# Will this change to a Trainium2 kernel pass its check?

The kernel runs 3 model parts in a row (whispd, granmoe, helium) on the 8 cores of one Trainium2 chip. It is written with Tile and Bass and kept as a source tree under src/, which a build step joins into one file. The check builds it, runs it in the instruction-level simulator with the race detector on, and compares the outputs with a reference. The source before the change passes.

## The change

~~~diff
--- a/src/granmoe/combine.py
+++ b/src/granmoe/combine.py
@@ -9,10 +9,11 @@
         wait(k, k.dve, ("moe.y", n + 1), ("moe.eighth", 2))
         cols = slice(512 * n, 512 * n + 512)
         k.dve.scalar_tensor_tensor(out=t.part_m[:, cols], in0=k.ps[n][:, :], scalar=FACTOR, in1=t.eighth[:, cols], op0=MUL, op1=ADD).then_inc(k.sem("moe.part"), 1)
-def helium_rows(k):
+def scatter_helium(k):
+    wait(k, k.pool, ("moe.part", 2))
+    exchange.scatter(k, "x2_in", k.t.x2_in[:], k.t.part_m[1:49:2, :], "R (S i) c -> S (R i) c")
+def gather_helium(k):
     t = k.t
-    wait(k, k.pool, ("moe.part", 2))
-    exchange.scatter(k, "x2_in", t.x2_in[:], t.part_m[1:49:2, :], "R (S i) c -> S (R i) c")
     exchange.landed(k, k.pe, "x2_in")
     wait(k, k.pe, ("moe.part", 2))
     for n in (0, 1):
--- a/src/granmoe/experts.py
+++ b/src/granmoe/experts.py
@@ -47,7 +47,7 @@
         last = chain(k.pe, k.ps[n][:, :], [(t.hidden_t[:, e % 2, c, :], getattr(t, f"wd{e}")[:, c, 512 * n : 512 * n + 512]) for c in range(4)], opens=e == 0)
         if e == EXPERTS - 1:
             last.then_inc(k.sem("moe.y"), 1)
-def emit(k, index, between):
+def emit(k, index):
     order = tokens.ORDER
     products(k, 0, order, index)
     hidden(k, 0)
@@ -56,7 +56,6 @@
         turned(k, e - 1)
         products(k, e, order[5:], index)
         hidden(k, e)
-        between(e)
         down(k, e - 1, index)
     turned(k, EXPERTS - 1)
     down(k, EXPERTS - 1, index)
--- a/src/granmoe/loads.py
+++ b/src/granmoe/loads.py
@@ -4,8 +4,8 @@
     gain = k.ins["granmoe_g_m"]
     rows = [(k.t.moe_gain_in[:, s : s + n], gain[f : f + 128 * n].rearrange("(p c) -> p c", c=n)) for s, f, n in BLOCKS]
     return rows + [(k.t.gates[:], k.ins["granmoe_gates"][:, :])]
-GATES = {(1, "wu"): [("heads2", 32), ("heads2.left", 32)], (2, "wu"): [("y0", 48)]}
-TRICKLE = ((1, "wg"), (2, "wg"))
+GATES = {(1, "wu"): [("heads2", 32), ("heads2.left", 32)], (2, "wg"): [("y0", 48)]}
+TRICKLE = ((1, "wg"),)
 def weights(k):
     out = []
     for e in range(EXPERTS):
@@ -19,5 +19,5 @@
         rows, step = k.ins["granmoe_w_down"][e].rearrange("(p c) n -> p c n", c=4), 1 if (e, "wd") in TRICKLE else 4
         for c in range(0, 4, step):
             out.append(Load(f"wd{e}.{c}", getattr(k.t, f"wd{e}")[:, c : c + step, :], rows[:, c : c + step, :], (), step == 1))
-    return out[:-1], out[-1:]
+    return out
 
--- a/src/helium/loads.py
+++ b/src/helium/loads.py
@@ -12,12 +12,12 @@
     wqkv = t.wqkv[:].rearrange("p (h c) n -> p h c n", h=2)
     proj = lambda name: k.ins["helium_w_" + name].rearrange("(h p c) n -> p h c n", h=2, c=8)
     cache = lambda name: k.ins[f"helium_{name}_past"].rearrange("b o s e -> s (b o) e")
-    early, out = [], []
+    out = []
     for name, lo, hi in (("q", 0, 256), ("k", 256, 384), ("v", 384, 512)):
         for h in range(2):
-            early.append(Load(f"w{name}_h.{h}", wqkv[:, h, :, lo:hi], proj(name)[:, h], READ))
+            out.append(Load(f"w{name}_h.{h}", wqkv[:, h, :, lo:hi], proj(name)[:, h], READ))
     out.append(Load("k_cache", t.k_cache[:], cache("k"), READ))
     out.append(Load("v_cache", t.v_cache[:], cache("v"), READ))
     out.append(Load("woh", t.woh[:], k.ins["helium_w_o"].rearrange("(p j) n -> p j n", j=16), READ))
-    return early, out
+    return out
 
--- a/src/schedule.py
+++ b/src/schedule.py
@@ -9,8 +9,7 @@
 from src.helium import tokens as helium_tokens
 from src.whispd import biases, cross_attn, cross_kv, cross_q, handover, loads, mlp, norms, out_proj, qkv, self_attn
 def emit(k):
-    (experts_weights, last_down), (projections, rest) = granmoe_loads.weights(k), helium_loads.weights(k)
-    every = loads.weights(k) + experts_weights + projections + last_down + rest
+    every = loads.weights(k) + granmoe_loads.weights(k) + helium_loads.weights(k)
     index = {load.name: i for i, load in enumerate(every)}
     enter(k, every)
     whispd(k, index)
@@ -94,14 +93,19 @@
     granmoe_tokens.factor(k)
     tables.silu(k)
     granmoe_tokens.eighth(k)
-    experts.emit(k, index, between=lambda e: [fold.chunk(k, c, index) for c in range(4 * e - 4, 4 * e) if e < 3])
+    experts.emit(k, index)
     combine.part(k)
 def helium(k, index):
     tables.logs(k)
     warm.spin(k, 20, bank=3)
-    combine.helium_rows(k)
+    combine.scatter_helium(k)
     for n in range(3):
         cache.keys(k, n, index)
+    for c in range(4):
+        fold.chunk(k, c, index)
+    combine.gather_helium(k)
+    for c in range(4, 8):
+        fold.chunk(k, c, index)
     warm.spin(k, 20, bank=4)
     helium_tokens.emit(k)
     combine.scattered(k)
~~~

## Review

The diff moves fold.chunk from the experts' between hook to the helium stage and reorders the loads list that schedule.py passes to enter. Where in src/ are Load, TRICKLE, GATES and enter defined, and where is fold.chunk called?

~~~text
$ grep -rnE 'fold|Load\b|READ\b|TRICKLE|GATES|def enter|def stream|woh|wo_f|\bindex\[|def wait|def chain' src
src/schedule.py:6:from src.helium import attend, cache, fold, output
src/schedule.py:20:def enter(k, every):
src/schedule.py:78:    consts.emit_folds(k)
src/schedule.py:97:    experts.emit(k, index, between=lambda e: [fold.chunk(k, c, index) for c in range(4 * e - 4, 4 * e) if e < 3])
src/common/stream.py:1:RING, TRICKLE = 8, 3
src/common/stream.py:2:class Load:
src/common/stream.py:13:        ahead = i - (TRICKLE if load.trickle else RING)
src/common/stream.py:20:    complete(k, engine, index[name])
src/common/order.py:1:def wait(k, engine, *conditions):
src/common/consts.py:25:def emit_folds(k):
src/common/consts.py:28:        for out, rows, n in ((t.fold24, 96, 24), (t.fold16, 128, 16), (t.fold3, 24, 3)):
src/common/plan.py:9:    ("fold24", [96, 24], BF16),
src/common/plan.py:10:    ("fold16", [128, 16], BF16),
src/common/plan.py:11:    ("fold3", [24, 3], BF16),
src/common/matmul.py:1:def chain(pe, out, pairs, opens=False):
src/whispd/handover.py:5:OWN, READ = 24, 128
src/whispd/handover.py:24:        chain(k.pe, k.ps[2 + bank][0:OWN, 0 : hi - lo], [(t.fold24[:], t.slices[:, lo:hi])], opens=True).then_inc(k.sem("hand.pe"), 1)
src/whispd/handover.py:30:    exchange.to_all(k, "y0", _cut(k, t.y0, 0, READ))
src/whispd/handover.py:31:    exchange.to_root(k, "y0_rest", _cut(k, t.y0_rest, READ, 192))
src/whispd/loads.py:1:from src.common.stream import Load
src/whispd/loads.py:22:    return [Load(f"{dst}.{i}", w[:, n * i : n * i + n, :], src[:, n * i : n * i + n, :], after if i == 0 else (), trickle) for i in range(pieces)]
src/whispd/loads.py:26:    mem = [Load(f"mem.{a}", k.t.mem[:, a:b, :], mem[:, a:b, :]) for a, b in ((0, 1), (1, 3), (3, 6))]
src/whispd/loads.py:29:        Load("x", k.t.x[:], k.ins["whispd_x"].rearrange("(p r) d -> r p d", p=2)),
src/whispd/loads.py:41:        *[Load(f"wdown.{i}", k.t.wdown[:, 3 * i : 3 * i + 3, :], down[:, 3 * i : 3 * i + 3, :], heads if i == 0 else ()) for i in range(2)],
src/granmoe/experts.py:9:from src.granmoe.loads import TRICKLE
src/granmoe/experts.py:11:    return slot // 2 * 2 if (e, matrix) in TRICKLE else (0, 0, 2, 2, 2, 2, 6, 6)[slot]
src/granmoe/experts.py:43:    for c in range(4) if (e, "wd") in TRICKLE else (0,):
src/granmoe/loads.py:1:from src.common.stream import Load
src/granmoe/loads.py:7:GATES = {(1, "wu"): [("heads2", 32), ("heads2.left", 32)], (2, "wu"): [("y0", 48)]}
src/granmoe/loads.py:8:TRICKLE = ((1, "wg"), (2, "wg"))
src/granmoe/loads.py:13:            src, dst, trickle = k.ins["granmoe_w_" + name], getattr(k.t, f"{short}{e}"), (e, short) in TRICKLE
src/granmoe/loads.py:17:                    after = GATES.get((e, short), ()) if s + c == 0 else ()
src/granmoe/loads.py:18:                    out.append(Load(f"{short}{e}.{s + c}", dst[:, s + c : s + c + step, :], rows[:, c : c + step, :], after, trickle))
src/granmoe/loads.py:19:        rows, step = k.ins["granmoe_w_down"][e].rearrange("(p c) n -> p c n", c=4), 1 if (e, "wd") in TRICKLE else 4
src/granmoe/loads.py:21:            out.append(Load(f"wd{e}.{c}", getattr(k.t, f"wd{e}")[:, c : c + step, :], rows[:, c : c + step, :], (), step == 1))
src/granmoe/combine.py:19:        chain(k.pe, k.ps[n][0:3, :], [(t.fold3[:], t.x2_in[:, 512 * n : 512 * n + 512])], opens=True).then_inc(k.sem("x2.pe"), 1)
src/granmoe/combine.py:34:        chain(k.pe, k.ps[n][0:16, :], [(t.fold16[:], t.y1_in[:, 512 * n : 512 * n + 512])], opens=True).then_inc(k.sem("y1.pe"), 1)
src/build.py:35:            if isinstance(n, ast.Name) and not isinstance(n.ctx, ast.Load):
src/build.py:87:            assert isinstance(n.ctx, ast.Load) and n.lineno == n.end_lineno, f"{at}: not supported"
src/helium/output.py:13:    need(k, k.pe, index, "woh")
(53 lines in all)
~~~

The result points to src/common/stream.py lines 1 to 20 for RING, TRICKLE and the Load class, and to src/schedule.py for enter and the stage order; the definitions inside fold were not shown. What does each load wait for in the ring, and what increments does it raise?

~~~text
$ cat -n src/common/stream.py | sed -n '1,60p'
1	RING, TRICKLE = 8, 3
2	class Load:
3	    def __init__(self, name, dst, src, after=(), trickle=False):
4	        self.name, self.dst, self.src, self.after, self.trickle = name, dst, src, after, trickle
5	def slot(k, i):
6	    return k.sem(f"stream.{i % RING}")
7	def complete(k, engine, i):
8	    engine.wait_ge(slot(k, i), 16 * (i // RING + 1))
9	def issue(k, loads):
10	    for i, load in enumerate(loads):
11	        for name, count in load.after:
12	            k.sp.wait_ge(k.sem(name), count)
13	        ahead = i - (TRICKLE if load.trickle else RING)
14	        if ahead >= 0:
15	            complete(k, k.sp, ahead)
16	        if load.trickle and i >= RING:
17	            complete(k, k.sp, i - RING)
18	        k.sp.dma_start(out=load.dst, in_=load.src).then_inc(slot(k, i), 16)
19	def need(k, engine, index, name):
20	    complete(k, engine, index[name])
~~~

The first grep printed src/schedule.py with enter at line 20 and experts.emit at line 97. In which order do the stages emit, and what comes after the whispd handover?

~~~text
$ cat -n src/schedule.py | sed -n '9,88p'
9	from src.helium import tokens as helium_tokens
10	from src.whispd import biases, cross_attn, cross_kv, cross_q, handover, loads, mlp, norms, out_proj, qkv, self_attn
11	def emit(k):
12	    (experts_weights, last_down), (projections, rest) = granmoe_loads.weights(k), helium_loads.weights(k)
13	    every = loads.weights(k) + experts_weights + projections + last_down + rest
14	    index = {load.name: i for i, load in enumerate(every)}
15	    enter(k, every)
16	    whispd(k, index)
17	    granmoe(k, index)
18	    helium(k, index)
19	    settle(k)
20	def enter(k, every):
21	    vectors.fetch(k, k.sp, "kv", loads.group(k, "kv"))
22	    stream.issue(k, every)
23	    tables.logs(k)
24	    k.locate()
25	    consts.emit(k)
26	    exchange.meet(k)
27	    for name in ("gain", "qkv", "cross", "mlp"):
28	        vectors.fetch(k, k.pool, name, loads.group(k, name))
29	    vectors.fetch(k, k.pool, "granmoe", granmoe_loads.vectors(k))
30	    vectors.fetch(k, k.pool, "helium", helium_loads.vectors(k))
31	def whispd(k, index):
32	    t = k.t
33	    k.pe.wait_ge(k.sem("consts.pool"), 1)
34	    warm.spin(k, 40)
35	    wait(k, k.pe, ("vec.kv", 32), ("consts.dve", 2))
36	    norms.statistics(k, index)
37	    biases.emit(k, 0)
38	    norms.normalize(k)
39	    cross_kv.turned(k, 0, index)
40	    cross_kv.lifted(k, 0)
41	    for i in range(cross_kv.OWN):
42	        if i + 1 < cross_kv.OWN:
43	            cross_kv.turned(k, i + 1, index)
44	            cross_kv.lifted(k, i + 1)
45	        cross_kv.products(k, i, index)
46	        cross_kv.copies(k, i)
47	        if i == 2:
48	            norms.turn_in(k)
49	        if i == 4:
50	            wait(k, k.pe, ("vec.qkv", 48), ("ln_a.hi", 3))
51	            qkv.seed(k)
52	            biases.emit(k, 1)
53	        if i in (3, 5):
54	            cross_kv.piece(k, i // 4)
55	    qkv.emit(k, index)
56	    self_attn.scores(k)
57	    warm.spin(k, 6)
58	    self_attn.maxima(k)
59	    self_attn.shift(k)
60	    warm.spin(k, 8)
61	    self_attn.mix(k)
62	    warm.spin(k, 8)
63	    self_attn.turned(k)
64	    out_proj.gather(k, "heads", t.mix_t, t.mix_all, ("self.dve", 5))
65	    out_proj.seed_x(k, index)
66	    norms.other_gains(k)
67	    cross_q.seed(k)
68	    warm.spin(k, 24)
69	    out_proj.project(k, "heads", index, "wo", 2, t.mix_all)
70	    norms.before_cross(k, meanwhile=lambda: warm.spin(k, 30))
71	    cross_q.emit(k, index)
72	    out_proj.seed_bias(k)
73	    cross_attn.emit(k)
74	    cross_attn.finish(k)
75	    out_proj.gather(k, "heads2", t.mix_t2, t.mix_all2, ("cross.mix_t", 1))
76	    mlp.seed(k)
77	    warm.spin(k, 30, bank=3)
78	    consts.emit_folds(k)
79	    out_proj.project(k, "heads2", index, "wco", 6, t.mix_all2)
80	    norms.before_mlp(k, meanwhile=lambda: warm.spin(k, 30, bank=3))
81	    tables.gelu(k)
82	    mlp.up(k, index)
83	    mlp.quarter(k)
84	    tables.logs(k)
85	    mlp.down(k, index)
86	    handover.emit(k)
87	def granmoe(k, index):
88	    granmoe_tokens.gain(k)
~~~

The first grep printed src/granmoe/experts.py line 11, where TRICKLE chooses which weight load a slot needs. How do gate, up and down products wait on the loads, and which PSUM banks and engines do they use around the removed between hook?

~~~text
$ cat -n src/granmoe/experts.py | sed -n '1,65p'
1	from src.common import exchange
2	from src.common.kinds import FN, MUL
3	from src.common.matmul import chain
4	from src.common.order import wait
5	from src.common.stream import need
6	from src.common.transpose import turn
7	from src.granmoe import tokens
8	from src.granmoe.config import EXPERTS
9	from src.granmoe.loads import TRICKLE
10	def block(e, matrix, slot):
11	    return slot // 2 * 2 if (e, matrix) in TRICKLE else (0, 0, 2, 2, 2, 2, 6, 6)[slot]
12	def products(k, e, slots, index):
13	    t, ring, order = k.t, e % 2, tokens.ORDER
14	    seen = {(w, block(e, w, slot)) for w in ("wg", "wu") for slot in order[: order.index(slots[0])]}
15	    for slot in slots:
16	        if e == 0:
17	            tokens.ready(k, k.pe, slot)
18	        for w, bank, done, used in (("wg", 4, "moe.g", "moe.silu"), ("wu", 6, "moe.u", "moe.hid")):
19	            if slot == order[0] and e >= 2:
20	                wait(k, k.pe, (used, e - 1))
21	            if (w, block(e, w, slot)) not in seen:
22	                need(k, k.pe, index, f"{w}{e}.{block(e, w, slot)}")
23	                seen.add((w, block(e, w, slot)))
24	            last = k.pe.matmul(k.ps[bank + ring][:, :], lhsT=t.h_m[:, slot, :], rhs=getattr(t, f"{w}{e}")[:, slot, :], start=slot == order[0], stop=slot == order[-1], skip_group_check=True)
25	            if slot == order[-1]:
26	                last.then_inc(k.sem(done), 1)
27	def hidden(k, e):
28	    t, ring = k.t, e % 2
29	    wait(k, k.act, ("moe.g", e + 1), ("moe.hid", max(e - 1, 0)), ("moe.rs", 2))
30	    k.act.activation(out=t.silu[:, ring, :], in_=k.ps[4 + ring][:, :], func=FN.Silu, scale=t.moe_rstd[:, 0:1]).then_inc(k.sem("moe.silu"), 1)
31	    wait(k, k.dve, ("moe.u", e + 1), ("moe.silu", e + 1), ("moe.t", max(e - 1, 0)), ("moe.gated", 1))
32	    k.dve.scalar_tensor_tensor(out=t.hidden[:, ring, :], in0=k.ps[6 + ring][:, :], scalar=t.gated[:, e : e + 1], in1=t.silu[:, ring, :], op0=MUL, op1=MUL).then_inc(k.sem("moe.hid"), 1)
33	def turned(k, e):
34	    t, ring = k.t, e % 2
35	    wait(k, k.pe, ("moe.hid", e + 1), ("moe.hid_t", max(e - 1, 0)))
36	    turn(k.pe, [(k.pb[2 + ring][:, 128 * c : 128 * c + 128], t.hidden[:, ring, c:512:4]) for c in range(4)], t.ident).then_inc(k.sem("moe.t"), 1)
37	    wait(k, k.dve, ("moe.t", e + 1))
38	    if e == 0:
39	        exchange.left(k, k.dve, ("slices", 32), ("heads", 32), ("heads2", 32))
40	    k.dve.tensor_copy(out=t.hidden_t[:, ring], in_=k.pb[2 + ring][:, 0:512].rearrange("f (c t) -> f c t", c=4)).then_inc(k.sem("moe.hid_t"), 1)
41	def down(k, e, index):
42	    t = k.t
43	    for c in range(4) if (e, "wd") in TRICKLE else (0,):
44	        need(k, k.pe, index, f"wd{e}.{c}")
45	    wait(k, k.pe, ("moe.hid_t", e + 1))
46	    for n in (0, 1):
47	        last = chain(k.pe, k.ps[n][:, :], [(t.hidden_t[:, e % 2, c, :], getattr(t, f"wd{e}")[:, c, 512 * n : 512 * n + 512]) for c in range(4)], opens=e == 0)
48	        if e == EXPERTS - 1:
49	            last.then_inc(k.sem("moe.y"), 1)
50	def emit(k, index, between):
51	    order = tokens.ORDER
52	    products(k, 0, order, index)
53	    hidden(k, 0)
54	    for e in range(1, EXPERTS):
55	        products(k, e, order[:5], index)
56	        turned(k, e - 1)
57	        products(k, e, order[5:], index)
58	        hidden(k, e)
59	        between(e)
60	        down(k, e - 1, index)
61	    turned(k, EXPERTS - 1)
62	    down(k, EXPERTS - 1, index)
~~~

stream.py 13 to 18 makes load i wait for i-8, a trickle load also for i-3; granmoe starts at schedule.py 87; experts.py 22 names loads through block. The hazards are names that block no longer matches, fold order, and memory freed by y0. Do the new names from the hunk in src/granmoe/loads.py match experts.py 11, and which wait would wg2.0 take?

~~~text
$ cat -n src/granmoe/loads.py | sed -n '1,24p'
1	from src.common.stream import Load
2	from src.granmoe.config import BLOCKS, EXPERTS
3	def vectors(k):
4	    gain = k.ins["granmoe_g_m"]
5	    rows = [(k.t.moe_gain_in[:, s : s + n], gain[f : f + 128 * n].rearrange("(p c) -> p c", c=n)) for s, f, n in BLOCKS]
6	    return rows + [(k.t.gates[:], k.ins["granmoe_gates"][:, :])]
7	GATES = {(1, "wu"): [("heads2", 32), ("heads2.left", 32)], (2, "wu"): [("y0", 48)]}
8	TRICKLE = ((1, "wg"), (2, "wg"))
9	def weights(k):
10	    out = []
11	    for e in range(EXPERTS):
12	        for short, name in (("wg", "gate"), ("wu", "up")):
13	            src, dst, trickle = k.ins["granmoe_w_" + name], getattr(k.t, f"{short}{e}"), (e, short) in TRICKLE
14	            for s, f, n in BLOCKS:
15	                rows, step = src[e, f : f + 128 * n, :].rearrange("(p c) n -> p c n", c=n), 2 if trickle else n
16	                for c in range(0, n, step):
17	                    after = GATES.get((e, short), ()) if s + c == 0 else ()
18	                    out.append(Load(f"{short}{e}.{s + c}", dst[:, s + c : s + c + step, :], rows[:, c : c + step, :], after, trickle))
19	        rows, step = k.ins["granmoe_w_down"][e].rearrange("(p c) n -> p c n", c=4), 1 if (e, "wd") in TRICKLE else 4
20	        for c in range(0, 4, step):
21	            out.append(Load(f"wd{e}.{c}", getattr(k.t, f"wd{e}")[:, c : c + step, :], rows[:, c : c + step, :], (), step == 1))
22	    return out[:-1], out[-1:]
~~~

Lines 11 and 16 to 18 of src/granmoe/loads.py name loads by slot offset, with BLOCKS not printed, and wg2.0 would take the y0 wait that wu2.0 has. Line 22 returns the last down load apart, and schedule.py 13 puts it behind the projections. The helium hunk shows READ on them: which semaphores does READ name, and so what did that last load stand behind?

~~~text
$ cat -n src/helium/loads.py | sed -n '1,25p'
1	from src.common.stream import Load
2	READ = (("moe.turned", 2),)
3	def vectors(k):
4	    t = k.t
5	    rows = [(t.hel_gain_in[:].rearrange("p (h c) -> p h c", h=2), k.ins["helium_g_a"].rearrange("(h p c) -> p h c", h=2, c=8))]
6	    for out, name in ((t.cos_in, "cos"), (t.sin_in, "sin")):
7	        src = k.ins["helium_" + name].rearrange("o i -> i o")
8	        rows += [(out[odd:128:2, :], src) for odd in (0, 1)]
9	    return rows
10	def weights(k):
11	    t = k.t
12	    wqkv = t.wqkv[:].rearrange("p (h c) n -> p h c n", h=2)
13	    proj = lambda name: k.ins["helium_w_" + name].rearrange("(h p c) n -> p h c n", h=2, c=8)
14	    cache = lambda name: k.ins[f"helium_{name}_past"].rearrange("b o s e -> s (b o) e")
15	    early, out = [], []
16	    for name, lo, hi in (("q", 0, 256), ("k", 256, 384), ("v", 384, 512)):
17	        for h in range(2):
18	            early.append(Load(f"w{name}_h.{h}", wqkv[:, h, :, lo:hi], proj(name)[:, h], READ))
19	    out.append(Load("k_cache", t.k_cache[:], cache("k"), READ))
20	    out.append(Load("v_cache", t.v_cache[:], cache("v"), READ))
21	    out.append(Load("woh", t.woh[:], k.ins["helium_w_o"].rearrange("(p j) n -> p j n", j=16), READ))
22	    return early, out
~~~

READ is moe.turned 2, so the last down load stood behind that wait on the sync queue and after the change it stands ahead of it, and y0 48 becomes the after condition of wg2.0. Who raises moe.turned, and at which slots does BLOCKS start?

~~~text
$ grep -rnE '"(wd2|wg2|wu2|wd1|wg1|wu1|wqkv|k_cache|v_cache|woh|y0_rest|y0|slices|h_m|h_mid|wdown|wup|x2_in|part_m|eighth|hidden|hidden_t|mem|k_t|kv_new)"|moe\.turned|wd\{|BLOCKS =|def (place|over|share|alloc|plan)|\.under\(|ZONES|REGION' src
src/schedule.py:121:    sent = {"meet": 16, "heads": 32, "kv.in0": 16, "kv.in1": 16, "heads2": 32, "slices": 32, "x2_in": 16, "x2": 16, "y1_in": 16, "mix_h": 16, "y1": 8}
src/schedule.py:123:    exchange.left_by_some(k, "y0", 64, handover.READERS)
src/schedule.py:124:    exchange.left_by_some(k, "y0_rest", 8, handover.OTHERS)
src/schedule.py:125:    exchange.at_root(k, ("y0_rest", 24), ("y1", 64))
src/common/arena.py:6:REGIONS = {}
src/common/arena.py:9:    REGIONS[_name] = (_at, _size)
src/common/arena.py:18:    assert at <= REGIONS[region][1], (region, start, at)
src/common/arena.py:20:def place(nc, placings):
src/common/arena.py:23:        tensor = nc.alloc_sbuf_tensor_at(name, list(shape), dtype, offset=FIRST + REGIONS[region][0] + at)
src/whispd/handover.py:19:    exchange.within_half(k, "slices", lambda g, member: (t.slices[OWN * g : OWN * g + OWN], t.part[OWN * member : OWN * member + OWN]))
src/whispd/handover.py:21:    exchange.landed(k, k.pe, "slices", 32)
src/whispd/handover.py:30:    exchange.to_all(k, "y0", _cut(k, t.y0, 0, READ))
src/whispd/handover.py:31:    exchange.to_root(k, "y0_rest", _cut(k, t.y0_rest, READ, 192))
src/whispd/plan.py:8:    ("mem", [128, 6, 768], BF16),
src/whispd/plan.py:14:    ("wup", [128, 6, 768], BF16),
src/whispd/plan.py:15:    ("wdown", [128, 6, 768], BF16),
src/whispd/plan.py:48:    ("slices", [96, 768], BF16),
src/whispd/plan.py:49:    ("y0", [128, 768], BF16),
src/whispd/plan.py:61:OVER_MEM, _ = lay("state", AT["mem_t"] + 1536, [("y0_rest", [64, 768], BF16)])
src/whispd/loads.py:40:        *_rows(k, "wup", "w_up", 6, trickle=True),
src/granmoe/tokens.py:16:    exchange.landed(k, k.pe, "y0", 48)
src/granmoe/tokens.py:22:        turn(k.pe, blocks, t.ident).then_inc(k.sem("moe.turned"), 1)
src/granmoe/tokens.py:23:    wait(k, k.dve, ("moe.turned", 1), ("moe.gain", 1))
src/granmoe/tokens.py:27:    wait(k, k.act, ("moe.turned", 2), ("moe.gain", 1))
src/granmoe/tokens.py:46:    exchange.landed(k, k.pool, "y0", 48)
src/granmoe/experts.py:39:        exchange.left(k, k.dve, ("slices", 32), ("heads", 32), ("heads2", 32))
src/granmoe/experts.py:44:        need(k, k.pe, index, f"wd{e}.{c}")
src/granmoe/experts.py:47:        last = chain(k.pe, k.ps[n][:, :], [(t.hidden_t[:, e % 2, c, :], getattr(t, f"wd{e}")[:, c, 512 * n : 512 * n + 512]) for c in range(4)], opens=e == 0)
src/granmoe/config.py:3:BLOCKS = ((0, 0, 2), (2, 256, 4), (6, 768, 2))
src/granmoe/plan.py:15:    ("h_m", [128, 8, 128], BF16),
src/granmoe/plan.py:16:    ("eighth", [128, 1024], BF16),
src/granmoe/plan.py:18:    ("hidden", [128, 2, 512], BF16),
src/granmoe/plan.py:23:    ("hidden_t", [128, 2, 4, 128], BF16),
src/granmoe/plan.py:24:    ("part_m", [128, 1024], BF16),
src/granmoe/loads.py:7:GATES = {(1, "wu"): [("heads2", 32), ("heads2.left", 32)], (2, "wu"): [("y0", 48)]}
src/granmoe/loads.py:21:            out.append(Load(f"wd{e}.{c}", getattr(k.t, f"wd{e}")[:, c : c + step, :], rows[:, c : c + step, :], (), step == 1))
src/granmoe/combine.py:15:    exchange.scatter(k, "x2_in", t.x2_in[:], t.part_m[1:49:2, :], "R (S i) c -> S (R i) c")
src/granmoe/combine.py:16:    exchange.landed(k, k.pe, "x2_in")
src/build.py:181:    def place(name):
src/helium/output.py:13:    need(k, k.pe, index, "woh")
(51 lines in all)
~~~

The grep showed who raises moe.turned (src/granmoe/tokens.py 22) and BLOCKS as slots 0, 2 and 6, which match experts.py 11; for bytes it printed y0, mem and hidden_t lines but no wd2 placement, and it left the writers of y0 open. src/granmoe/plan.py lists granmoe tensors: where do wg2, wu2 and wd2 lie, and over which tensors?

~~~text
$ cat -n src/granmoe/plan.py | sed -n '1,60p'
1	from src.common.arena import lay
2	from src.common.kinds import BF16, F32
3	from src.whispd import plan as before
4	EXPERTS, _ = lay("experts", 0, [(f"{n}{e}", [128, 4, 1024] if n == "wd" else [128, 8, 512], BF16) for e in range(4) for n in ("wg", "wu", "wd")])
5	CONSTS, CONSTS_END = lay("consts", before.CONSTS_END, [
6	    ("moe_gain_in", [128, 8], BF16),
7	    ("moe_gain", [128, 8], F32),
8	    ("gates", [128, 4], BF16),
9	    ("gated", [128, 4], F32),
10	    ("moe_squares", [128, 2], F32),
11	    ("moe_sum", [128, 1], F32),
12	    ("moe_rstd", [128, 1], F32),
13	])
14	LOW, LOW_END = lay("state", 0, [
15	    ("h_m", [128, 8, 128], BF16),
16	    ("eighth", [128, 1024], BF16),
17	    ("silu", [128, 2, 512], F32),
18	    ("hidden", [128, 2, 512], BF16),
19	    ("scratch", [128, 768], BF16),
20	])
21	assert LOW_END <= before.AT["keys_c"]
22	HIGH, HIGH_END = lay("state", before.AT["keys_c"], [
23	    ("hidden_t", [128, 2, 4, 128], BF16),
24	    ("part_m", [128, 1024], BF16),
25	    ("y1_own", [16, 1024], BF16),
26	])
27	assert HIGH_END <= before.AT["keys_c"] + 7680
28	FAR, FAR_END = lay("state", before.AT["values_c"], [
29	    ("y1_in", [128, 1024], BF16),
30	    ("y1", [128, 1024], BF16),
31	    ("x2_own", [3, 1024], BF16),
32	])
33	assert FAR_END <= before.AT["mem_t"] + 1536
34	PLACES = EXPERTS + CONSTS + LOW + HIGH + FAR
~~~

src/granmoe/plan.py line 4 puts wg, wu and wd of four experts in region experts from byte 0. That line names no earlier tenant. The plan names src/whispd/plan.py as before: in which regions do the whispd weights and y0 lie?

~~~text
$ cat -n src/whispd/plan.py | sed -n '1,75p'
1	from src.common import plan as shared
2	from src.common.arena import lay
3	from src.common.kinds import BF16, F32
4	STREAM, _ = lay("stream", 0, [
5	    ("wq", [128, 6, 192], BF16),
6	    ("wk", [128, 6, 192], BF16),
7	    ("wv", [128, 6, 192], BF16),
8	    ("mem", [128, 6, 768], BF16),
9	    ("wck", [128, 6, 192], BF16),
10	    ("wcv", [128, 6, 192], BF16),
11	    ("wo", [128, 6, 768], BF16),
12	    ("wcq", [128, 6, 192], BF16),
13	    ("wco", [128, 6, 768], BF16),
14	    ("wup", [128, 6, 768], BF16),
15	    ("wdown", [128, 6, 768], BF16),
16	])
17	CONSTS, CONSTS_END = lay("consts", shared.END, [
18	    ("rows", [1, 4224], BF16),
19	    ("gains_in", [128, 36], BF16),
20	    ("gains", [128, 36], F32),
21	    ("k_bias", [128, 2, 3], F32),
22	    ("v_bias", [128, 2, 192], BF16),
23	])
24	STATE, STATE_END = lay("state", 0, [
25	    ("x", [96, 2, 768], BF16),
26	    ("xn", [96, 2, 768], BF16),
27	    ("h_t", [128, 6, 192], BF16),
28	    ("ln_stats", [96, 2, 2, 6], F32),
29	    ("ln_mean", [96, 2, 2], F32),
30	    ("ln_rstd", [96, 2], F32),
31	    ("ln_shift", [96, 1], F32),
32	    ("neg", [96, 3], BF16),
33	    ("neg9", [96, 9], F32),
34	    ("inverse", [96, 3], F32),
35	    ("queries", [65, 3, 96], BF16),
36	    ("keys", [65, 3, 192], BF16),
37	    ("values", [96, 2, 3, 65], BF16),
38	    ("probs", [96, 2, 288], BF16),
39	    ("mixed", [96, 192], BF16),
40	    ("mix_t", [32, 576], BF16),
41	    ("mix_all", [128, 6, 96], BF16),
42	    ("queries_c", [65, 3, 96], BF16),
43	    ("keys_c", [65, 12, 3, 128], BF16),
44	    ("values_c", [128, 12, 3, 65], BF16),
45	    ("mem_t", [128, 2, 6, 128], BF16),
46	    ("mix_t2", [32, 576], BF16),
47	    ("mix_all2", [128, 6, 96], BF16),
48	    ("slices", [96, 768], BF16),
49	    ("y0", [128, 768], BF16),
50	])
51	AT = {name: at for name, _, _, _, at in STATE}
52	OVER_X, _ = lay("state", AT["x"], [("probs_c", [128, 3, 12, 96], BF16)])
53	OVER_PROBS, _ = lay("state", AT["x"], [("quarter_x", [96, 768], F32)])
54	OVER_KEYS, _ = lay("state", AT["keys_c"], [
55	    ("hid_t", [128, 6, 96], BF16),
56	    ("part", [96, 768], BF16),
57	])
58	OWN, OVER_END = lay("state", AT["keys_c"] + 7680, [("own", [24, 768], BF16)])
59	AT |= {name: at for name, _, _, _, at in OVER_KEYS}
60	assert OVER_END <= AT["values_c"]
61	OVER_MEM, _ = lay("state", AT["mem_t"] + 1536, [("y0_rest", [64, 768], BF16)])
62	PLACES = STREAM + CONSTS + STATE + OWN + OVER_MEM + OVER_X + OVER_PROBS + OVER_KEYS
~~~

The whispd plan puts its weights in region stream and y0 in region state, apart by name from region experts; whether the regions overlap those lines do not show. The moved call of schedule.py 97 leads to src/helium/fold.py, imported at line 6. Which engine runs a chunk, which loads and semaphores does it wait for, and which tiles and counts does it write?

~~~text
$ cat -n src/helium/fold.py | sed -n '1,40p'
1	from src.common.kinds import ADD, FN, MUL
2	from src.common.order import wait
3	from src.common.stream import need
4	from src.helium.config import CHUNKS
5	def chunk(k, c, index):
6	    t = k.t
7	    if c == 0:
8	        for h in (0, 1):
9	            for n in ("q", "k", "v"):
10	                for engine in (k.act, k.dve):
11	                    need(k, engine, index, f"w{n}_h.{h}")
12	        wait(k, k.act, ("rot.dve", 1))
13	    wait(k, k.act, ("fold.dve", max(c - 1, 0)))
14	    second = t.second[:, c % 2, :]
15	    k.act.activation(out=second, in_=t.wqkv[:, CHUNKS + c, :], func=FN.Copy, scale=t.hel_gain[:, CHUNKS + c : CHUNKS + c + 1]).then_inc(k.sem("fold.act"), 1)
16	    wait(k, k.dve, ("fold.act", c + 1), ("rot.dve", 1))
17	    k.dve.scalar_tensor_tensor(out=t.wqkv[:, c, :], in0=t.wqkv[:, c, :], scalar=t.hel_gain[:, c : c + 1], in1=second, op0=MUL, op1=ADD).then_inc(k.sem("fold.dve"), 1)
~~~

fold.py 8 to 17 puts chunks on k.act and k.dve, gated by six projection loads, rot.dve 1, fold.act and fold.dve, and overwrites wqkv through second. Open: who waits on fold.dve before reading wqkv, who raises rot.dve, and how src/common/arena.py places experts, stream and state. Which lines of src/ show these?

~~~text
$ grep -rnE 'fold\.(act|dve)|rot\.dve|second|wqkv|_size|_at\b|FIRST|^    \("(stream|experts|state|consts)"|lay\("(experts|stream|far|cache|helium)|"(k_cache|v_cache|woh|x2_in)", \[' src
src/common/arena.py:5:FIRST, END = 16512, 229344
src/common/arena.py:7:_at = 0
src/common/arena.py:8:for _name, _size in (("stream", 61440), ("experts", 98304), ("consts", 12800), ("state", 40288)):
src/common/arena.py:9:    REGIONS[_name] = (_at, _size)
src/common/arena.py:10:    _at += _size
src/common/arena.py:11:assert FIRST + _at <= END, FIRST + _at
src/common/arena.py:23:        tensor = nc.alloc_sbuf_tensor_at(name, list(shape), dtype, offset=FIRST + REGIONS[region][0] + at)
src/common/arena.py:33:        nc.sbuf_tensor("slab", [128, END - FIRST], mybir.dt.uint8),
src/common/exchange.py:5:    k.pool.remote_sem_update_broadcast(k.sem("meet"), k.sem("meet.left"), replica_group_size=8)
src/common/prenorm.py:35:def transposed(k, name, m, gain, bias, bank, out, ready_at):
src/common/prenorm.py:38:        wait(k, k.pe, *ready_at[i])
src/whispd/plan.py:4:STREAM, _ = lay("stream", 0, [
src/granmoe/plan.py:4:EXPERTS, _ = lay("experts", 0, [(f"{n}{e}", [128, 4, 1024] if n == "wd" else [128, 8, 512], BF16) for e in range(4) for n in ("wg", "wu", "wd")])
src/helium/plan.py:5:STREAM, _ = lay("stream", 0, [
src/helium/plan.py:6:    ("wqkv", [128, 16, 512], BF16),
src/helium/plan.py:7:    ("woh", [128, 16, 256], BF16),
src/helium/plan.py:8:    ("k_cache", [128, 24, 128], BF16),
src/helium/plan.py:9:    ("v_cache", [128, 24, 128], BF16),
src/helium/plan.py:13:    ("x2_in", [24, 1024], BF16),
src/helium/plan.py:43:FAR, _ = lay("state", whispd.STATE_END, [("second", [128, 2, 512], BF16)])
src/helium/fold.py:12:        wait(k, k.act, ("rot.dve", 1))
src/helium/fold.py:13:    wait(k, k.act, ("fold.dve", max(c - 1, 0)))
src/helium/fold.py:14:    second = t.second[:, c % 2, :]
src/helium/fold.py:15:    k.act.activation(out=second, in_=t.wqkv[:, CHUNKS + c, :], func=FN.Copy, scale=t.hel_gain[:, CHUNKS + c : CHUNKS + c + 1]).then_inc(k.sem("fold.act"), 1)
src/helium/fold.py:16:    wait(k, k.dve, ("fold.act", c + 1), ("rot.dve", 1))
src/helium/fold.py:17:    k.dve.scalar_tensor_tensor(out=t.wqkv[:, c, :], in0=t.wqkv[:, c, :], scalar=t.hel_gain[:, c : c + 1], in1=second, op0=MUL, op1=ADD).then_inc(k.sem("fold.dve"), 1)
src/helium/cache.py:13:    t, dve, d = k.t, k.dve, k.sem("rot.dve")
src/helium/loads.py:12:    wqkv = t.wqkv[:].rearrange("p (h c) n -> p h c n", h=2)
src/helium/loads.py:18:            early.append(Load(f"w{name}_h.{h}", wqkv[:, h, :, lo:hi], proj(name)[:, h], READ))
src/helium/qkv.py:9:    wait(k, pe, ("hel.dve", 1), ("fold.dve", CHUNKS))
src/helium/qkv.py:11:        last = pe.matmul(k.ps[4][0:B, :], lhsT=t.h_h[:, c, :], rhs=t.wqkv[:, c, :], start=c == 0, stop=c == CHUNKS - 1, skip_group_check=True)
src/helium/qkv.py:24:    wait(k, pe, ("hel.dve", 3), ("rot.dve", 8))
~~~

qkv.py 9 waits on fold.dve CHUNKS before reading wqkv; arena.py 8 keeps experts, stream and state apart; cache.py 13 names rot.dve. Still open: cache.keys now stands on the engines ahead of the moe.part wait in gather_helium. Which banks, tiles and waits does src/helium/cache.py use, and where does src/helium/plan.py start its state layouts beside second?

~~~text
$ grep -rnE 'lay\(|assert|"(k|r|c)[a-z_0-9]*", \[|ps\[|pb\[|def (keys|turned|values|rot|tables|rotary|angles)|turn\(|d, |dve\.|wait\(|cache\.|moe\.' src/helium
src/helium/tokens.py:10:    turn(k.pe, [(k.pb[2][:, B * c : B * c + B], t.x2[:, c:1024:CHUNKS]) for c in range(CHUNKS)], t.ident).then_inc(k.sem("hel.pe"), 1)
src/helium/tokens.py:11:    wait(k, k.dve, ("hel.pe", 1))
src/helium/tokens.py:12:    k.dve.tensor_copy(out=t.h_h[:], in_=k.pb[2][:, 0 : CHUNKS * B].rearrange("p (c b) -> p c b", c=CHUNKS)).then_inc(k.sem("hel.dve"), 1)
src/helium/tokens.py:13:    wait(k, k.act, ("hel.dve", 1))
src/helium/tokens.py:14:    k.act.activation(out=t.squares[:], in_=k.pb[2][:, 0 : CHUNKS * B], func=FN.Square).then_inc(k.sem("hel.act"), 1)
src/helium/tokens.py:17:    wait(k, k.pe, ("hel.act", 1))
src/helium/tokens.py:18:    out = k.ps[3][0:B, 0:1]
src/helium/tokens.py:20:    wait(k, k.act, ("hel.pe", 3))
src/helium/tokens.py:22:    wait(k, k.act, ("hel.act", 2))
src/helium/output.py:9:    wait(k, k.pe, ("hel.dve", 4))
src/helium/output.py:10:    chain(k.pe, k.ps[6][0:B, 0:256], [(t.ident[0:B, 0:B], t.x2[:, ds(k.at.pe_column, 256)])], opens=True)
src/helium/output.py:15:    chain(k.pe, k.ps[6][0:B, 0:256], [(t.mix_hall[:, j, :], t.woh[:, j, :]) for j in range(16)]).then_inc(k.sem("hel.pe"), 1)
src/helium/output.py:16:    wait(k, k.dve, ("hel.pe", 11))
src/helium/output.py:17:    k.dve.tensor_copy(out=t.y_own[:], in_=k.ps[6][0:B, 0:256]).then_inc(k.sem("hel.dve"), 1)
src/helium/output.py:18:    wait(k, k.pool, ("hel.dve", 14))
src/helium/plan.py:5:STREAM, _ = lay("stream", 0, [
src/helium/plan.py:8:    ("k_cache", [128, 24, 128], BF16),
src/helium/plan.py:10:    ("keys_t", [128, 24, 130], BF16),
src/helium/plan.py:21:CONSTS, _ = lay("consts", before.CONSTS_END, [
src/helium/plan.py:24:    ("cos_in", [128, 1], BF16),
src/helium/plan.py:30:LOW, LOW_END = lay("state", before.LOW_END, [
src/helium/plan.py:43:FAR, _ = lay("state", whispd.STATE_END, [("second", [128, 2, 512], BF16)])
src/helium/plan.py:44:assert LOW_END <= whispd.AT["keys_c"]
src/helium/fold.py:12:        wait(k, k.act, ("rot.dve", 1))
src/helium/fold.py:13:    wait(k, k.act, ("fold.dve", max(c - 1, 0)))
src/helium/fold.py:15:    k.act.activation(out=second, in_=t.wqkv[:, CHUNKS + c, :], func=FN.Copy, scale=t.hel_gain[:, CHUNKS + c : CHUNKS + c + 1]).then_inc(k.sem("fold.act"), 1)
src/helium/fold.py:16:    wait(k, k.dve, ("fold.act", c + 1), ("rot.dve", 1))
src/helium/fold.py:17:    k.dve.scalar_tensor_tensor(out=t.wqkv[:, c, :], in0=t.wqkv[:, c, :], scalar=t.hel_gain[:, c : c + 1], in1=second, op0=MUL, op1=ADD).then_inc(k.sem("fold.dve"), 1)
src/helium/cache.py:8:    wait(k, k.pool, ("mlp.down", 2))
src/helium/cache.py:10:        wait(k, k.pool, ("cache.zero", i))
src/helium/cache.py:11:        k.pool.memset(tensor[:], 0.0).then_inc(k.sem("cache.zero"), 1)
src/helium/cache.py:12:def rotation(k):
src/helium/cache.py:15:    wait(k, dve, ("vec.helium", 80))
src/helium/cache.py:16:    dve.tensor_copy(out=t.hel_gain[:], in_=t.hel_gain_in[:]).then_inc(d, 1)
src/helium/cache.py:17:    dve.tensor_reduce(out=t.turn_by[:, 0:1], in_=t.ident[:, even], axis=FREE, op=ADD).then_inc(d, 1)
src/helium/cache.py:18:    dve.tensor_copy(out=t.turn_by[:, 3:4], in_=t.cos_in[:]).then_inc(d, 1)
src/helium/cache.py:19:    dve.wait_ge(d, 3)
src/helium/cache.py:20:    dve.tensor_scalar(out=t.turn_by[:, 1:2], in0=t.turn_by[:, 0:1], scalar1=2.0, scalar2=-1.0, op0=MUL, op1=ADD).then_inc(d, 1)
src/helium/cache.py:21:    dve.wait_ge(d, 4)
src/helium/cache.py:22:    dve.tensor_tensor(out=t.turn_by[:, 2:3], in0=t.turn_by[:, 1:2], in1=t.sin_in[:], op=MUL).then_inc(d, 1)
(94 lines in all)
~~~

The lines did not show the banks of cache.keys, since the output stopped in rotation; they did show helium/plan.py 43 placing second at whispd.STATE_END and 44 ending LOW before keys_c, and cache.py 16 writing hel_gain under rot.dve. Does the changed kernel pass the check?

## Verdict

1. The change makes wg2 whole-block loads, moves the y0 48 wait from wu2.0 to wg2.0, puts wd3 ahead of the helium loads, and moves the eight fold chunks behind cache.keys, four on each side of gather_helium. 2. Names: BLOCKS starts at 0, 2 and 6; without TRICKLE, experts.py 11 gives the same three for wg2, so each need finds its load. The names are closed. 3. Memory: wd3 formerly stood behind moe.turned 2. arena.py 8 separates experts from stream and state, and granmoe/plan.py 4 gives each expert weight its own bytes. Memory is closed. 4. Counts: stream.py 13 to 18 still makes load i wait for load i-8, and index is built from the new list. The counts are closed. 5. Queue: wg2 now waits for y0, but the whispd loads stand ahead and wu2, behind wg2, already needed y0. No cycle was seen; the senders of y0 were not read in full. 6. Fold: fold.py 13 and 16 order second and wqkv by fold.act and fold.dve; qkv.py 9 waits for fold.dve CHUNKS before the matmul at line 11. The fold is closed. 7. The risk that weighs most: cache.keys now precedes the PE waits for x2_in and moe.part 2 in gather_helium. If keys wrote banks 0 or 1, combine.part could still be reading them. The banks of keys were not printed, so this is open; other banks are likely, and turned(3) and down(3) wait for moe.hid and moe.hid_t. Likely result: passes.

Forecast: passes.

## The check

~~~text
tile_stack_whispd_granmoe_helium.py: 46 modules, 1509 lines
Relative error of output 0 in the simulator: 4.667e-03
Relative error of output 1 in the simulator: 5.049e-03
Relative error of output 2 in the simulator: 6.017e-03
1 passed
~~~

## What the pass rests on

The check passed, with outputs within 6.017e-03, so the open risk of cache.keys did not fire. The earlier grep stopped at src/helium/cache.py line 22, before keys. Which PSUM banks does keys write, and which waits precede those writes now that gather_helium follows?

~~~text
$ cat -n src/helium/cache.py | sed -n '1,60p'
1	from src.common.kinds import ADD, FREE, MUL
2	from src.common.order import wait
3	from src.common.stream import need
4	from src.common.transpose import turn
5	from src.helium.config import E
6	GROUP = 8
7	def zeros(k):
8	    wait(k, k.pool, ("mlp.down", 2))
9	    for i, tensor in enumerate((k.t.q_sparse, k.t.p_sparse)):
10	        wait(k, k.pool, ("cache.zero", i))
11	        k.pool.memset(tensor[:], 0.0).then_inc(k.sem("cache.zero"), 1)
12	def rotation(k):
13	    t, dve, d = k.t, k.dve, k.sem("rot.dve")
14	    even, odd = slice(0, 127, 2), slice(1, 128, 2)
15	    wait(k, dve, ("vec.helium", 80))
16	    dve.tensor_copy(out=t.hel_gain[:], in_=t.hel_gain_in[:]).then_inc(d, 1)
17	    dve.tensor_reduce(out=t.turn_by[:, 0:1], in_=t.ident[:, even], axis=FREE, op=ADD).then_inc(d, 1)
18	    dve.tensor_copy(out=t.turn_by[:, 3:4], in_=t.cos_in[:]).then_inc(d, 1)
19	    dve.wait_ge(d, 3)
20	    dve.tensor_scalar(out=t.turn_by[:, 1:2], in0=t.turn_by[:, 0:1], scalar1=2.0, scalar2=-1.0, op0=MUL, op1=ADD).then_inc(d, 1)
21	    dve.wait_ge(d, 4)
22	    dve.tensor_tensor(out=t.turn_by[:, 2:3], in0=t.turn_by[:, 1:2], in1=t.sin_in[:], op=MUL).then_inc(d, 1)
23	    dve.tensor_scalar(out=t.turned_cos[:], in0=t.ident[:], scalar1=t.turn_by[:, 3:4], scalar2=None, op0=MUL).then_inc(d, 1)
24	    dve.wait_ge(d, 6)
25	    for out, src in ((even, odd), (odd, even)):
26	        dve.scalar_tensor_tensor(out=t.turn_all[:, out], in0=t.ident[:, src], scalar=t.turn_by[:, 2:3], in1=t.turned_cos[:, out], op0=MUL, op1=ADD).then_inc(d, 1)
27	def keys(k, n, index):
28	    t, bank = k.t, k.pb[5 + n]
29	    need(k, k.pe, index, "k_cache")
30	    turn(k.pe, [(bank[:, E * i : E * i + E], t.k_cache[:, GROUP * n + i, :]) for i in range(GROUP)], t.ident).then_inc(k.sem("cache.turned"), 1)
31	    engine = k.act if n == 1 else k.dve
32	    wait(k, engine, ("cache.turned", n + 1), ("mlp.down", 2))
33	    copy = engine.copy if n == 1 else engine.tensor_copy
34	    copy(out=t.keys_t[:, GROUP * n : GROUP * n + GROUP, 0:E], in_=bank[:, :].rearrange("e (b s) -> e b s", b=GROUP)).then_inc(k.sem("cache.copied" if n == 1 else "cache.copied_dve"), 1)
~~~

cache.py 28 puts keys in banks 5 to 7, which combine.part, reading the first banks, does not touch, so that hazard is closed. After the moved chunks, src/helium/qkv.py 9 waits for hel.dve 1 and fold.dve CHUNKS. Which matmuls stand behind that wait, and does anything else there order the PE after the fold writes?

~~~text
$ cat -n src/helium/qkv.py | sed -n '1,30p'
1	from src.common.kinds import FN, MUL
2	from src.common.matmul import chain
3	from src.common.order import wait
4	from src.common.transpose import turn
5	from src.helium import tokens
6	from src.helium.config import B, CHUNKS, E, SCALE, STEP
7	def project(k):
8	    t, pe = k.t, k.pe
9	    wait(k, pe, ("hel.dve", 1), ("fold.dve", CHUNKS))
10	    for c in range(CHUNKS):
11	        last = pe.matmul(k.ps[4][0:B, :], lhsT=t.h_h[:, c, :], rhs=t.wqkv[:, c, :], start=c == 0, stop=c == CHUNKS - 1, skip_group_check=True)
12	    last.then_inc(k.sem("hel.pe"), 1)
13	    tokens.factor(k)
14	    wait(k, k.dve, ("hel.pe", 2), ("hel.act", 3))
15	    k.dve.tensor_scalar(out=t.qkv[:], in0=k.ps[4][0:B, :], scalar1=t.hel_rstd[:, 0:1], scalar2=None, op0=MUL).then_inc(k.sem("hel.dve"), 1)
16	def sparse(tensor):
17	    return tensor[:].rearrange("p (b x) -> p b x", x=STEP)[:, :, 0:33:32]
18	def rotate(k):
19	    t, pe = k.t, k.pe
20	    wait(k, pe, ("hel.dve", 2), ("cache.copied_dve", 2), ("cache.copied", 1))
21	    turn(pe, [(k.pb[5][:, B * i : B * i + B], t.qkv[:, E * i : E * i + E]) for i in range(3)], t.ident).then_inc(k.sem("hel.pe"), 1)
22	    wait(k, k.dve, ("hel.pe", 4))
23	    k.dve.tensor_copy(out=t.qk_t[:], in_=k.pb[5][:, 0 : 3 * B]).then_inc(k.sem("hel.dve"), 1)
24	    wait(k, pe, ("hel.dve", 3), ("rot.dve", 8))
25	    chain(pe, k.ps[6][:, 0:B], [(t.turn_all[:], t.qk_t[:, 0:B])], opens=True).then_inc(k.sem("hel.pe"), 1)
26	    chain(pe, k.ps[7][:, 0 : 2 * B], [(t.turn_all[:], t.qk_t[:, B : 3 * B])], opens=True).then_inc(k.sem("hel.pe"), 1)
27	    wait(k, k.dve, ("hel.pe", 5), ("cache.zero", 2))
28	    k.dve.tensor_scalar(out=sparse(t.q_sparse)[:, :, 0], in0=k.ps[6][:, 0:B], scalar1=SCALE, scalar2=None, op0=MUL).then_inc(k.sem("hel.dve"), 1)
29	    wait(k, k.act, ("hel.pe", 6), ("cache.zero", 2))
30	    k.act.activation(out=sparse(t.q_sparse)[:, :, 1], in_=k.ps[7][:, 0:B], func=FN.Copy, scale=SCALE).then_inc(k.sem("hel.act"), 1)
~~~

Earlier lines, tokens.py 12 and fold.py 17, show hel.dve raised on the same engine as fold.dve, and the diff places the chunks before helium_tokens. Does the race detector take an engine's later increment as ordering its earlier writes, or must each write carry its own increment?

~~~text
$ grep -rnE 'in.order|program order|same engine|race detector|RaceCondition|vector clock' docs
(library or docs, not printed)
~~~

qkv.py 9 to 11 shows the PE reading wqkv[:, c, :] for c in range(CHUNKS) directly behind hel.dve 1 and fold.dve CHUNKS. The docs grep pointed to docs/trainium-docs/engines/02-vector-engine.md, lines 333 to 354, on held instructions. Does a later Vector increment such as hel.dve 1 cover an earlier fold write there, so that the fold.dve wait is redundant?

~~~text
$ cat -n docs/trainium-docs/engines/02-vector-engine.md | sed -n '318,362p'
(library or docs, not printed)
~~~

Lines 318 to 357 of 02-vector-engine.md say an unwaited Vector pair is not always safe on one engine, but did not settle a PE read ordered by a later Vector increment. Does lib/concourse state how the detector orders an engine's earlier writes behind its later increment?

~~~text
$ grep -rnE '(race|Race).*(order|engine|increment|in.order)|(in.order|program.order).*(complet|retire|engine|increment)' lib/concourse
(library or docs, not printed)
~~~

The lib grep listed files but no rule that settles the Vector question, so whether hel.dve 1 alone covers fold.dve stays open. The wait to leave out is thus the one of fold.py 10 and 11 on k.act, since the issue waits of the ring put k_cache behind no more than loads eight places back. Does the race detector report the ACT read of wqkv without it?

The need on k.act at src/helium/fold.py lines 9 to 11 keeps the first ACT reads of wqkv behind the six projection loads. The change moves those loads behind wd3 and the chunks behind cache.keys. The k_cache wait reached through cache.turned cannot stand in: the ring at stream.py 13 to 15 puts its issue behind the load eight places earlier, while the projections are the six just before it. The need on k.dve holds DVE, not the first ACT reads of wqkv. Without the ACT wait, the activation reads wqkv unordered with the DMA writes, which should be a data race.

~~~diff
--- a/src/helium/fold.py
+++ b/src/helium/fold.py
@@ -7,7 +7,7 @@
     if c == 0:
         for h in (0, 1):
             for n in ("q", "k", "v"):
-                for engine in (k.act, k.dve):
+                for engine in (k.dve,):
                     need(k, engine, index, f"w{n}_h.{h}")
         wait(k, k.act, ("rot.dve", 1))
     wait(k, k.act, ("fold.dve", max(c - 1, 0)))
~~~

Data race: the build likely succeeds, then the race detector should raise RaceCondition in the simulator between a DMA write of wqkv by a projection load and the ACT activation of fold.chunk at src/helium/fold.py line 15.

~~~text
tile_stack_whispd_granmoe_helium.py: 46 modules, 1509 lines
Relative error of output 0 in the simulator: 4.667e-03
Relative error of output 1 in the simulator: 5.049e-03
Relative error of output 2 in the simulator: 6.017e-03
1 passed
~~~

The last result answers the question with no: the kernel passed without the ACT wait, so some other order covers that read, or the detector does not see the pair; the output does not show which. Two hand-split loops must raise fold.dve to CHUNKS for qkv.py 9. Does the PE stop there when one chunk is missing?

The change splits the fold by hand into range(4) and range(4, 8) around gather_helium. Each fold.chunk raises fold.dve by one at src/helium/fold.py line 17, and src/helium/qkv.py line 9 holds the PE until fold.dve reaches CHUNKS, so the two ranges together must supply the whole count. Without chunk 7 the count ends at seven, no other line of src/ raises fold.dve, and the PE should wait for ever ahead of the projection matmuls, with DVE then blocked at qkv.py line 14 on hel.pe.

~~~diff
--- a/src/schedule.py
+++ b/src/schedule.py
@@ -104,7 +104,7 @@
     for c in range(4):
         fold.chunk(k, c, index)
     combine.gather_helium(k)
-    for c in range(4, 8):
+    for c in range(4, 7):
         fold.chunk(k, c, index)
     warm.spin(k, 20, bank=4)
     helium_tokens.emit(k)
~~~

Deadlock: likely in the run rather than at the build, with the PE waiting at src/helium/qkv.py line 9 for fold.dve to reach 8 while it stands at 7, on all 8 cores.

~~~text
tile_stack_whispd_granmoe_helium.py: 46 modules, 1509 lines
E   concourse.bass_interp.DeadlockException: Deadlock detected!
Core 3 deadlocked waiting for Sem232 (Activation_sequencer_88), sem=0 is_ge 1 in I-26836
Core 3 deadlocked waiting for Sem222 (y1.act), sem=0 is_ge 2 in I-21638
Core 3 deadlocked waiting for Sem216 (hel.pe), sem=1 is_ge 2 in I-21570
Core 3 deadlocked waiting for Sem209 (fold.dve), sem=7 is_ge 8 in I-21548
Core 3 deadlocked waiting for Sem216 (hel.pe), sem=1 is_ge 3 in I-21566
(cores stuck: [0, 1, 2, 3, 4, 5, 6, 7]; every core's waits and its program are in check.log)
1 failed
~~~

## Why

The changed kernel passed. In src/helium/fold.py line 17 each chunk raises fold.dve by one, and src/helium/qkv.py line 9 holds the PE until CHUNKS; the two ranges still supply eight. The run with range(4, 7) bears this out: it deadlocked with fold.dve at 7, waiting for 8. No run isolates the moves of wd3, of the y0 wait or of cache.keys.

The forecast of a data race slipped in concluding, from the issue waits of the ring alone, that the k_cache wait could not stand in for the k.act need. Without that need the check passed with the same errors; whether another order covers the read or the detector does not see the pair was not isolated.

In these versions, eight chunks emitted before helium_tokens.emit met the fold.dve wait, beside the experts or after cache.keys, and seven left it unmet.

Read before the verdict: src/common/stream.py:1-60, src/schedule.py:9-88, src/granmoe/experts.py:1-65, src/granmoe/loads.py:1-24, src/helium/loads.py:1-25, src/granmoe/plan.py:1-60, src/whispd/plan.py:1-75, src/helium/fold.py:1-40.
